# Will this change to a Trainium2 kernel pass its check?

The kernel runs 3 model parts in a row (qwen306, citri, f5) on the 8 cores of one Trainium2 chip. It is written with Tile and Bass and kept as a source tree under src/, which a build step joins into one file. The check builds it, runs it in the instruction-level simulator with the race detector on, and compares the outputs with a reference. The source before the change passes.

## The change

~~~diff
--- a/src/f5/attention.py
+++ b/src/f5/attention.py
@@ -65,21 +65,24 @@
     rope(0)
     rope(1)
     s.ends_at(bias(2, ready[2], 1.0), f["rsA"])
-    s.pe.need(biased[2])
-    turned = s.pe(turn_blocks(s, ar.bank16(5), [cols(f["qb"][:, 2, :], i) for i in range(QT)]))
-    s.act.need(turned)
-    v = s.act(nc.scalar.copy(f["V"][:].rearrange("p i n -> p (i n)"), ar.bank16(5)[:, 0:512]))
-    s.ends_at(v, f["qb"])
     s.ends_at(out[1], f["t1"], f["t2"], f["turn"], f["cosT"], f["sinT"])
     s.ends_at(biased[2], f["bias"], f["qn"])
-    return out[1], v
+    def values():
+        s.pe.need(biased[2])
+        turned = s.pe(turn_blocks(s, ar.bank16(5), [cols(f["qb"][:, 2, :], i) for i in range(QT)]))
+        s.act.need(turned)
+        v = s.act(nc.scalar.copy(f["V"][:].rearrange("p i n -> p (i n)"), ar.bank16(5)[:, 0:512]))
+        s.ends_at(v, f["qb"])
+        return v
+    return out[1], values
 def attention(k):
     nc, f = k.nc, k.f
     with Section(k, "f5_attention") as s:
-        ready = qkv(k, s)
+        rotated, values = qkv(k, s)
+        ready = [rotated]
         def scores(u, acc):
             i, h = u // 2, 64 * (u % 2)
-            s.pe.need(ready[u > 3])
+            s.pe.need(ready[-1])
             return nc.tensor.matmul(acc[:, 0:512], f["qkT"][h : h + 64, 0, 128 * i : 128 * i + 128], f["qkT"][h : h + 64, 1, :], start=True, stop=True)
         def collect(t, acc):
             for h in (0, 64):
@@ -88,8 +91,9 @@
             return m
         room = lambda u: (k.arena.bank(u % 4), (a.exp.get(u - 4),))
         a = Attention(k, s, [QT] * QT, f, 0, scores, collect, room, dve_brings=lambda t: t % 2 == 0, idle=WARM["step"], depth=3)
-        for _ in a.run():
-            pass
+        for u in a.run():
+            if u == 0:
+                ready.append(values())
         s.ends_at(a.score[7], f["qkT"])
         s.ends_at(a.out[3], f["mS"])
         s.sp.need(a.out[3])
~~~

## Review

The change delays the V transpose and copy of f5_attention into the loop over a.run(). What surrounds the moved instructions in src/f5/attention.py, and which tiles and banks do they touch?

~~~text
$ cat -n src/f5/attention.py | sed -n '1,80p'
1	from concourse import mybir
2	from src.common.attend import Attention
3	from src.common.mm import blocks, chain, cols, turn_blocks
4	from src.common.norm import spread_rstd
5	from src.common.order import Section
6	from src.common.warm import warm
7	from src.f5.setup import scale_weights
8	from src.f5.config import EPS, KT, QT, SCALE, WARM, source
9	ALU, ACT = mybir.AluOpType, mybir.ActivationFunctionType
10	def centre(k):
11	    nc, f, ar = k.nc, k.f, k.arena
12	    with Section(k, "f5_centre") as s:
13	        for i in range(2):
14	            three = slice(3 * i, 3 * i + 3)
15	            m = s.dve(nc.vector.scalar_tensor_tensor(out=f[f"hS{i}"][:], in0=ar.bank(2)[:, 0:64].unsqueeze(1).to_broadcast([128, 3, 64]), scalar=-1.0, in1=k.t["y1T"][:, three, 0:64], op0=ALU.mult, op1=ALU.add))
16	            s.ends_at(m, f[f"hS{i}"])
17	        s.ends_at(m, ar.psum[1], k.t["y1T"])
18	def norm(k):
19	    nc, f, ar = k.nc, k.f, k.arena
20	    with Section(k, "f5_norm") as s:
21	        sq = [s.act(nc.scalar.activation(f["sq"][:, 3 * i : 3 * i + 3, :], f[f"hS{i}"][:], ACT.Square)) for i in range(2)]
22	        wide, m = spread_rstd(k, s, [f["sq"][:, i % 6, :] for i in range(KT)], [sq[i % 6 // 3] for i in range(KT)], 64, 1.0, EPS, 7, f["rs"], f["dg"], WARM["power"], 4)
23	        warm(k, s, WARM["norm"], 4)
24	        s.act.need(m)
25	        m = s.act(nc.scalar.copy(f["rsS"][:], wide))
26	        s.ends_at(m, f["rsS"], f["sq"], ar.psum[3], f["hS0"], f["hS1"])
27	        marks = [s.dve(nc.vector.tensor_scalar(out=f["xb"][:, i, :], in0=k.t["y1T"][:, source(i), 0:64], scalar1=f["mb"][:, i : i + 1], scalar2=None, op0=ALU.add)) for i in range(KT)]
28	        s.ends_at(marks[-1], f["xb"], f["mb"], k.t["y1T"])
29	        scale_weights(k, s)
30	def qkv(k, s):
31	    nc, f, c, ar = k.nc, k.f, k.consts, k.arena
32	    item, loaded = k.stream.use(s, "fqkv")
33	    warm(k, s, WARM["gather"], 5)
34	    s.pe.need(loaded)
35	    rstd = f["rsA"][:].rearrange("p r t -> p (r t)")
36	    biased, out = [], []
37	    def project(j, half):
38	        pairs = [(cols(blocks(item.t, KT)[:, 3 * half + kk, :], j), f[f"hA{half}"][:, :, kk, :]) for kk in range(3)]
39	        return chain(s, ar.bank(j), pairs, first=half == 0, more=half == 0)
40	    def bias(j, m, scale):
41	        s.dve.need(m)
42	        n = s.dve(nc.vector.tensor_tensor(out=f["qn"][:, j, :], in0=ar.bank(j), in1=rstd, op=ALU.mult))
43	        s.act.need(n)
44	        biased.append(s.act(nc.scalar.activation(f["qb"][:, j, :], f["qn"][:, j, :], ACT.Identity, bias=f["bias"][:, j : j + 1], scale=scale)))
45	        return n
46	    def rope(j):
47	        s.pe.need(biased[j])
48	        m = s.pe(nc.tensor.matmul(ar.bank(3 + j), f["turn"][:], f["qb"][:, j, :], start=True, stop=True))
49	        s.dve.need(biased[j])
50	        a = s.dve(nc.vector.tensor_tensor(out=f["t1"][:, j, :], in0=f["qb"][:, j, :], in1=f["cosT"][:], op=ALU.mult))
51	        s.dve.need(m)
52	        b = s.dve(nc.vector.tensor_tensor(out=f["t2"][:, j, :], in0=ar.bank(3 + j), in1=f["sinT"][:], op=ALU.mult))
53	        s.dve.need(a, b)
54	        out.append(s.dve(nc.vector.tensor_tensor(out=f["qkT"][:, j, :], in0=f["t1"][:, j, :], in1=f["t2"][:, j, :], op=ALU.add)))
55	    first = [project(j, 0) for j in range(3)][-1]
56	    s.ends_at(s.pe(first), f["hA0"])
57	    ready = [s.pe(project(j, 1)) for j in range(2)]
58	    s.sp.need(ready[0])
59	    k.stream.pump(s, "fdown1")
60	    ready.append(s.pe(project(2, 1)))
61	    k.stream.free(s, "fqkv", ready[2])
62	    s.ends_at(ready[2], f["hA1"])
63	    bias(0, ready[0], 1.0)
64	    bias(1, ready[1], SCALE)
65	    rope(0)
66	    rope(1)
67	    s.ends_at(bias(2, ready[2], 1.0), f["rsA"])
68	    s.pe.need(biased[2])
69	    turned = s.pe(turn_blocks(s, ar.bank16(5), [cols(f["qb"][:, 2, :], i) for i in range(QT)]))
70	    s.act.need(turned)
71	    v = s.act(nc.scalar.copy(f["V"][:].rearrange("p i n -> p (i n)"), ar.bank16(5)[:, 0:512]))
72	    s.ends_at(v, f["qb"])
73	    s.ends_at(out[1], f["t1"], f["t2"], f["turn"], f["cosT"], f["sinT"])
74	    s.ends_at(biased[2], f["bias"], f["qn"])
75	    return out[1], v
76	def attention(k):
77	    nc, f = k.nc, k.f
78	    with Section(k, "f5_attention") as s:
79	        ready = qkv(k, s)
80	        def scores(u, acc):
~~~

The moved code reads f["qb"], writes bank16(5) and f["V"]. Candidate hazards: bank 5 shared with the accumulators of Attention, readers of V before its copy, ends_at order, and scores on banks 0 to 3 without waiting. How does Attention.run order scores, values and its yields?

~~~text
$ cat -n src/common/attend.py | sed -n '1,80p'
1	from src.common.softmax import RowStats, exp_rows, normalize
2	from src.common.warm import warm
3	class Attention:
4	    def __init__(self, k, s, keys, tensors, stats, scores, collect, room=None, ahead=lambda u: True, dve_brings=lambda t: False, idle=0, depth=1):
5	        self.k, self.s, self.keys = k, s, keys
6	        self.prob = tensors["prob0"], tensors["prob1"]
7	        self.probT, self.v, self.stat = (tensors[n] for n in ("probT", "V", "stat"))
8	        self.emit, self.collect, self.room, self.ahead, self.dve_brings, self.idle = scores, collect, room or self.pairs, ahead, dve_brings, idle
9	        self.resumed, self.depth = False, depth
10	        self.rows = RowStats(self.stat[:, stats:], 2 * len(keys))
11	        self.score, self.exp, self.norm, self.turned, self.back, self.mixed, self.out, self.acc, self.chunks = ({} for _ in range(9))
12	    def p(self, u):
13	        return self.prob[u // 2 % 2][:, u % 2, 0 : 128 * self.keys[u // 2]]
14	    def pairs(self, u):
15	        return self.k.arena.psum[u % 2], (self.exp.get(u - 2),)
16	    def scores(self, u):
17	        self.acc[u], ready = self.room(u)
18	        self.s.pe.need(*ready)
19	        self.score[u] = self.s.pe(self.emit(u, self.acc[u]))
20	    def softmax(self, u):
21	        acc = self.acc[u][:, 0 : 128 * self.keys[u // 2]]
22	        self.exp[u] = exp_rows(self.k, self.s, self.rows, u, acc, self.p(u), self.score.get(u), self.turned.get(u // 2 - 2))
23	    def normalize(self, t):
24	        self.norm[t] = normalize(self.k, self.s, self.rows, 2 * t, [self.p(2 * t), self.p(2 * t + 1)], [self.exp.get(2 * t), self.exp.get(2 * t + 1)])
25	    def turn(self, t):
26	        s, chunks = self.s, []
27	        s.pe.need(self.norm.get(t))
28	        for b in range(0, self.keys[t], 4):
29	            bank = self.k.arena.bank16(4 + b // 4)
30	            s.pe.need(*(self.back[o][b // 4] for o in (t - 1, t - 2) if o in self.back and len(self.back[o]) > b // 4))
31	            for kt in range(b, min(b + 4, self.keys[t])):
32	                for h in range(2):
33	                    at = 256 * (kt - b) + 128 * h
34	                    m = self.k.nc.tensor.transpose(bank[:, at : at + 128], self.prob[t % 2][:, h, 128 * kt : 128 * kt + 128], self.k.consts.ident[:])
35	            chunks.append(s.pe(m))
36	        warm(self.k, s, self.idle, 7)
37	        self.turned[t], self.chunks[t] = chunks[-1], chunks
38	    def bring(self, t):
39	        nc, s, self.back[t] = self.k.nc, self.s, []
40	        for b in range(0, self.keys[t], 4):
41	            on_dve = b == 0 and (self.dve_brings(t) or t > len(self.keys) - 3)
42	            mover = s.dve if on_dve else s.act
43	            mover.need(self.chunks[t][b // 4] if t in self.chunks else None, self.mixed.get(t - 2))
44	            end = min(b + 4, self.keys[t])
45	            dst, src = self.probT[:, t % 2, 256 * b : 256 * end], self.k.arena.bank16(4 + b // 4)[:, 0 : 256 * (end - b)]
46	            self.back[t].append(mover(nc.vector.tensor_copy(dst, src) if on_dve else nc.scalar.copy(dst, src)))
47	    def values(self, t):
48	        s, acc = self.s, self.k.arena.bank(6)[:, 0:256]
49	        s.pe.need(self.out.get(t - 1))
50	        for kt in range(self.keys[t]):
51	            s.pe.need(self.back[t][kt // 4] if t in self.back else None)
52	            m = self.k.nc.tensor.matmul(acc, self.v[:, kt, :], self.probT[:, t % 2, 256 * kt : 256 * kt + 256], start=kt == 0, stop=kt == self.keys[t] - 1)
53	        self.mixed[t] = s.pe(m)
54	        warm(self.k, s, self.idle, 7)
55	        s.act.need(self.mixed[t])
56	        self.out[t] = self.collect(t, acc)
57	    def behind(self, t, h):
58	        if t > 0:
59	            self.turn(t - 1) if h else self.normalize(t - 1)
60	        if t > 1:
61	            self.values(t - 2) if h else self.bring(t - 2)
62	    def run(self):
63	        n = len(self.keys)
64	        for u in range(2 * n):
65	            for v in range(u, u + 1 + self.depth):
66	                if v < 2 * n and v not in self.acc and (v == u or self.ahead(v)):
67	                    self.scores(v)
68	            self.softmax(u)
69	            self.behind(u // 2, u % 2)
70	            yield u
71	        self.normalize(n - 1)
72	        self.bring(n - 2)
73	        self.turn(n - 1)
74	        self.bring(n - 1)
75	        self.values(n - 2)
76	        self.values(n - 1)
77	        last = n - 1
78	        self.lists(self.turned[last], *self.prob, self.k.consts.ident)
79	        self.lists(self.mixed[last], self.probT, self.v, self.k.arena.psum[2])
80	        self.lists(self.norm[last], self.stat)
~~~

Line 5 of attention.py imports Section from src/common/order.py. How does need turn into a wait or an order, and does ends_at depend on when it is called?

~~~text
$ cat -n src/common/order.py | sed -n '1,70p'
1	from typing import NamedTuple
2	class Mark(NamedTuple):
3	    lane: object
4	    n: int
5	class Lane:
6	    def __init__(self, engine, sem):
7	        self.engine, self.sem, self.n, self.seen = engine, sem, 0, {}
8	    def __call__(self, inst):
9	        inst.then_inc(self.sem, 1)
10	        self.n += 1
11	        return Mark(self, self.n)
12	    def need(self, *marks):
13	        for m in marks:
14	            if m is not None and self.seen.get(m.lane, 0) < m.n:
15	                self.engine.wait_ge(m.lane.sem, m.n)
16	                self.seen[m.lane] = m.n
17	class Section:
18	    def __init__(self, kit, name):
19	        self.kit, self.name, nc = kit, name, kit.nc
20	        self.pe = Lane(nc.tensor, kit.sems["pe"])
21	        self.act = Lane(nc.scalar, kit.sems["act"])
22	        self.dve = Lane(nc.vector, kit.sems["dve"])
23	        self.pool = Lane(nc.gpsimd, kit.sems["pool"])
24	        self.sp = Lane(nc.sync, kit.sems["sp"])
25	        self.dmas, self.ends, self.done = {}, {}, {}
26	    def __enter__(self):
27	        self.guard = self.kit.tc.tile_critical(name=self.name, done=self.done)
28	        self.guard.__enter__()
29	        return self
30	    def dma(self, sem, out, in_, engine=None):
31	        lane = self.dmas.setdefault(id(sem), Lane(None, sem))
32	        (engine or self.kit.nc.sync).dma_start(out=out, in_=in_).then_inc(sem, 16)
33	        lane.n += 16
34	        return Mark(lane, lane.n)
35	    def ends_at(self, mark, *tensors):
36	        for t in tensors:
37	            self.ends[id(t)] = (t, mark)
38	    def __exit__(self, *exc):
39	        if exc[0] is None:
40	            for t, mark in self.ends.values():
41	                self.done.setdefault((mark.lane.sem, mark.n), []).append(t[:])
42	            for lane in (self.pe, self.act, self.dve, self.pool, self.sp, *self.dmas.values()):
43	                if lane.n:
44	                    self.done.setdefault((lane.sem, lane.n), [])
45	        return self.guard.__exit__(*exc)
~~~

The lines shown of src/f5/attention.py stopped at line 80. What do collect, room and the rest of attention do, and which banks do they use after the loop?

~~~text
$ cat -n src/f5/attention.py | sed -n '76,130p'
76	def attention(k):
77	    nc, f = k.nc, k.f
78	    with Section(k, "f5_attention") as s:
79	        ready = qkv(k, s)
80	        def scores(u, acc):
81	            i, h = u // 2, 64 * (u % 2)
82	            s.pe.need(ready[u > 3])
83	            return nc.tensor.matmul(acc[:, 0:512], f["qkT"][h : h + 64, 0, 128 * i : 128 * i + 128], f["qkT"][h : h + 64, 1, :], start=True, stop=True)
84	        def collect(t, acc):
85	            for h in (0, 64):
86	                dst = f["mS"][h : h + 64, 2 * t : 2 * t + 2, :].rearrange("p s t -> p (s t)")
87	                m = s.act(nc.scalar.copy(dst, acc[h : h + 64, 2 * h : 2 * h + 128]))
88	            return m
89	        room = lambda u: (k.arena.bank(u % 4), (a.exp.get(u - 4),))
90	        a = Attention(k, s, [QT] * QT, f, 0, scores, collect, room, dve_brings=lambda t: t % 2 == 0, idle=WARM["step"], depth=3)
91	        for _ in a.run():
92	            pass
93	        s.ends_at(a.score[7], f["qkT"])
94	        s.ends_at(a.out[3], f["mS"])
95	        s.sp.need(a.out[3])
96	        k.stream.pump(s, "fdown3")
~~~

The lines so far showed scores(2) writing bank 2 in new code after a wait on out[1] alone, while line 42 reads bank 2 on DVE after out[1]. Also open: SBUF overlaps of qb, V, prob0 and stat. Where are these tiles placed?

~~~text
$ grep -rnE '"(qb|qn|V|prob0|prob1|probT|stat|rsA|qkT|bias|mS|t1|t2)"|depth=|WARM =' src/f5
src/f5/config.py:8:WARM = {"square": 4, "power": 4, "norm": 6, "gather": 8, "step": 2, "mix": 16}
src/f5/setup.py:74:        m = s.dve(nc.vector.tensor_scalar(out=f["bias"][:, j : j + 1], in0=acc[:, j : j + 1], scalar1=c.col(f"f5_b_{n}"), scalar2=scale, op0=ALU.add, op1=ALU.mult))
src/f5/setup.py:75:    s.ends_at(m, f["bias"], k.arena.psum[1], c.cols[2])
src/f5/plan.py:18:    "bias": (59296, [P, 3], F32),
src/f5/plan.py:28:    "rsA": (2048, [P, 8, 64], F32),
src/f5/plan.py:30:    "qn": (36864, [P, 3, 512], F32),
src/f5/plan.py:31:    "qb": (16384, [P, 3, 512], BF16),
src/f5/plan.py:32:    "t1": (59392, [P, 2, 512], BF16),
src/f5/plan.py:33:    "t2": (61440, [P, 2, 512], BF16),
src/f5/plan.py:34:    "qkT": (63488, [P, 2, 512], BF16),
src/f5/plan.py:35:    "V": (65536, [P, 4, 128], BF16),
src/f5/plan.py:38:    "probT": (24576, [P, 2, 1024], BF16),
src/f5/plan.py:39:    "stat": (28672, [P, 32], F32),
src/f5/plan.py:40:    "mS": (28800, [P, 8, 64], BF16),
src/f5/attention.py:35:    rstd = f["rsA"][:].rearrange("p r t -> p (r t)")
src/f5/attention.py:42:        n = s.dve(nc.vector.tensor_tensor(out=f["qn"][:, j, :], in0=ar.bank(j), in1=rstd, op=ALU.mult))
src/f5/attention.py:44:        biased.append(s.act(nc.scalar.activation(f["qb"][:, j, :], f["qn"][:, j, :], ACT.Identity, bias=f["bias"][:, j : j + 1], scale=scale)))
src/f5/attention.py:48:        m = s.pe(nc.tensor.matmul(ar.bank(3 + j), f["turn"][:], f["qb"][:, j, :], start=True, stop=True))
src/f5/attention.py:50:        a = s.dve(nc.vector.tensor_tensor(out=f["t1"][:, j, :], in0=f["qb"][:, j, :], in1=f["cosT"][:], op=ALU.mult))
src/f5/attention.py:52:        b = s.dve(nc.vector.tensor_tensor(out=f["t2"][:, j, :], in0=ar.bank(3 + j), in1=f["sinT"][:], op=ALU.mult))
src/f5/attention.py:54:        out.append(s.dve(nc.vector.tensor_tensor(out=f["qkT"][:, j, :], in0=f["t1"][:, j, :], in1=f["t2"][:, j, :], op=ALU.add)))
src/f5/attention.py:67:    s.ends_at(bias(2, ready[2], 1.0), f["rsA"])
src/f5/attention.py:69:    turned = s.pe(turn_blocks(s, ar.bank16(5), [cols(f["qb"][:, 2, :], i) for i in range(QT)]))
src/f5/attention.py:71:    v = s.act(nc.scalar.copy(f["V"][:].rearrange("p i n -> p (i n)"), ar.bank16(5)[:, 0:512]))
src/f5/attention.py:72:    s.ends_at(v, f["qb"])
src/f5/attention.py:73:    s.ends_at(out[1], f["t1"], f["t2"], f["turn"], f["cosT"], f["sinT"])
src/f5/attention.py:74:    s.ends_at(biased[2], f["bias"], f["qn"])
src/f5/attention.py:83:            return nc.tensor.matmul(acc[:, 0:512], f["qkT"][h : h + 64, 0, 128 * i : 128 * i + 128], f["qkT"][h : h + 64, 1, :], start=True, stop=True)
src/f5/attention.py:86:                dst = f["mS"][h : h + 64, 2 * t : 2 * t + 2, :].rearrange("p s t -> p (s t)")
src/f5/attention.py:90:        a = Attention(k, s, [QT] * QT, f, 0, scores, collect, room, dve_brings=lambda t: t % 2 == 0, idle=WARM["step"], depth=3)
src/f5/attention.py:93:        s.ends_at(a.score[7], f["qkT"])
src/f5/attention.py:94:        s.ends_at(a.out[3], f["mS"])
~~~

The attend.py lines showed softmax calling exp_rows with the score mark. Which engines run exp_rows and which waits do they take, and can ACT or DVE wait on something behind the moved transposes?

~~~text
$ cat -n src/common/softmax.py | sed -n '1,60p'
1	from concourse import mybir
2	ALU, ACT, AX = mybir.AluOpType, mybir.ActivationFunctionType, mybir.AxisListType
3	class RowStats:
4	    def __init__(self, ap, n):
5	        self.nm, self.total, self.rinv = (ap[:, n * i : n * i + n] for i in range(3))
6	def exp_rows(k, s, st, u, scores, p, written, p_free):
7	    col = lambda ap: ap[:, u : u + 1]
8	    s.dve.need(written)
9	    m = s.dve(k.nc.vector.tensor_reduce(out=col(st.nm), in_=scores, axis=AX.X, op=ALU.max, negate=True))
10	    s.act.need(m, p_free)
11	    return s.act(k.nc.scalar.activation(p, scores, ACT.Exp, bias=col(st.nm), accum_out=col(st.total)))
12	def normalize(k, s, st, u, blocks, ready):
13	    nc, n = k.nc, len(blocks)
14	    s.dve.need(*ready)
15	    m = s.dve(nc.vector.reciprocal(out=st.rinv[:, u : u + n], in_=st.total[:, u : u + n]))
16	    s.dve.need(m)
17	    for j, p in enumerate(blocks):
18	        m = s.dve(nc.vector.tensor_scalar(out=p, in0=p, scalar1=st.rinv[:, u + j : u + j + 1], scalar2=None, op0=ALU.mult))
19	    return m
~~~

The grep gave offsets for most tiles but no prob0 or prob1 line. Where do prob0 and prob1 lie against qb and qn in src/f5/plan.py?

~~~text
$ cat -n src/f5/plan.py | sed -n '1,60p'
1	from src.common.arena import BF16, F32, P
2	from src.f5.config import PARTS, WIDE
3	KEPT = {
4	    "turn": (5504, [P, P], BF16),
5	    "cosT": (6144, [P, 512], BF16),
6	    "sinT": (7168, [P, 512], BF16),
7	}
8	TABLE = {
9	    "cnat": (74240, [P, 2, 4, 32], BF16),
10	    "c32": (66048, [32, 2, 512], BF16),
11	    "spread": (68096, [32, P], BF16),
12	    "th": (58880, [P, 8], F32),
13	    "sc16": (58912, [P, 8], BF16),
14	    "modS": (58944, [P, 6], F32),
15	    "mod": (58976, [P, 48], F32),
16	    "mod1": (59168, [P, 16], F32),
17	    "mb": (59232, [P, 16], F32),
18	    "bias": (59296, [P, 3], F32),
19	    "rs": (59328, [P, 1], F32),
20	    "sh16": (59360, [P, 8], BF16),
21	    "wt": (59392, [P, 384], F32),
22	    "xb": (0, [P, 8, 64], F32),
23	    "cen": (2048, [P, 8, 64], F32),
24	    "nrm": (4096, [P, 8, 64], F32),
25	    "sq": (6144, [P, 8, 64], BF16),
26	    **{f"hS{i}": (7168 + 384 * i, [P, 3, 64], BF16) for i in range(2)},
27	    "rsS": (7936, [P, 64], F32),
28	    "rsA": (2048, [P, 8, 64], F32),
29	    **{f"hA{i}": (22880 + 3072 * i, [P, 8, 3, 64], BF16) for i in range(2)},
30	    "qn": (36864, [P, 3, 512], F32),
31	    "qb": (16384, [P, 3, 512], BF16),
32	    "t1": (59392, [P, 2, 512], BF16),
33	    "t2": (61440, [P, 2, 512], BF16),
34	    "qkT": (63488, [P, 2, 512], BF16),
35	    "V": (65536, [P, 4, 128], BF16),
36	    "dg": (70912, [P, 64], F32),
37	    **{f"prob{i}": (20480 + 2048 * i, [P, 2, 512], BF16) for i in range(2)},
38	    "probT": (24576, [P, 2, 1024], BF16),
39	    "stat": (28672, [P, 32], F32),
40	    "mS": (28800, [P, 8, 64], BF16),
41	    "mA": (29824, [P, 8, 64], BF16),
42	    "x2": (30848, [P, 8, 64], F32),
43	    "h2": (66816, [P, 8, 64], BF16),
44	    "hid": (67840, [P, 16, 64], BF16),
45	    "y2T": (69888, [P, 8, 64], BF16),
46	    "x16": (71168, [P, 8, 64], BF16),
47	    **{f"y2all{i}": (36864 + 4096 * i, [64, 8, WIDE], BF16) for i in range(PARTS)},
48	}
49	def loads(ins):
50	    def cut(k, a=0, b=None):
51	        return lambda t: t[:].rearrange("p (k n) -> p k n", k=k)[:, :, a:b]
52	    def rows(w):
53	        return w.rearrange("(k p) n -> p k n", p=P)
54	    out = [(f"fmod{j}", 3072, [(cut(4), rows(ins["f5_w_mod"][512 * j : 512 * (j + 1), :]))]) for j in range(2)]
55	    out.append(("fqkv", 3072, [(cut(8, 128 * j, 128 * (j + 1)), rows(ins[f"f5_w_{n}"])) for j, n in enumerate("qkv")]))
56	    out += [(f"fwo{j}", 4096, [(cut(4), rows(ins["f5_w_o"][512 * j : 512 * (j + 1), :]))]) for j in range(2)]
57	    out += [(f"fup{j}", 4096, [(cut(8), rows(ins["f5_w_up"][:, 512 * j : 512 * (j + 1)]))]) for j in range(4)]
58	    out += [(f"fdown{j}", 4096, [(cut(4), rows(ins["f5_w_down"][512 * j : 512 * (j + 1), :]))]) for j in range(4)]
59	    return out
~~~

The race detector's rules for PSUM are not shown yet. Do the docs pages say how unordered accesses to PSUM and critical sections are treated?

~~~text
$ grep -rnE 'race detector|[Rr]ace.*(PSUM|bank)|critical' docs
(library or docs, not printed)
~~~

plan.py put prob0 at 20480 and qb at 16384 with 3072 bytes, ending at 19456, so these two do not overlap. The docs grep pointed to 02-tile.md lines 118 to 155: does Tile order the body itself?

~~~text
$ cat -n docs/trainium-docs/programming-models/02-tile.md | sed -n '116,165p'
(library or docs, not printed)
~~~

The docs grep also pointed to 02-psum.md lines 189 and 206. Is a matmul write racing a Vector read of the same bank reported?

~~~text
$ cat -n docs/trainium-docs/memories/02-psum.md | sed -n '180,212p'
(library or docs, not printed)
~~~

02-tile.md says Tile adds no waits between the instructions of such a body, and 02-psum.md says the detector reports two unordered engines on one bank and quadrant. Bank 2 has no wait in the new order. Which result does the check report?

## Verdict

1. The change moves the V transposes, with PE's wait on biased[2], behind the first yield of Attention.run. Depth 3 emits scores 0 to 3 before that yield (attend.py lines 64 to 70).
2. Before: the PE waited for biased[2] (attention.py line 68) ahead of all scores. ACT made biased[2] after waiting for the DVE read of bank 2 (lines 42 to 44), so scores(2) could overwrite bank 2.
3. Now: scores 0 to 3 wait for ready[-1] = out[1]. The DVE issues out[1] in rope(1), before bias(2) reads bank 2 (line 67). room(2) gives bank 2 and exp.get(-2), which is None. Lane.need adds no other wait, and Tile adds none between the body's instructions. The matmul of scores(2) and the DVE read of bank 2 are unordered. This hazard should fire.
4. Bank 3 and bank 4: their rope reads precede out[1] on DVE; closed. Bank 5: turn with keys 4 uses bank 4, values bank 6, step warming bank 7; closed.
5. V: scores(4) on PE waits for v before any values matmul; closed.
6. SBUF: qb spans 16384 to 19456, prob0 starts at 20480. stat overlaps hA1, but the DVE reduce of exp_rows follows bias(2), which waited for ready[2]; closed.
7. Deadlock: the transposes wait for biased[2], which needs ready[2] and work issued earlier; closed.

Forecast: data race.

## The check

~~~text
tile_stack_qwen306_citri_f5.py: 34 modules, 1764 lines
E   concourse.bass_interp.WorkerRaceCondition: Worker process crashed during simulation: 1 (exit code 1), 2 (exit code 1), 4 (exit code 1), 6 (exit code 1), 7 (exit code 1), 8 (exit code 1)
E   Worker 1 raised bass_rust.PsumBankConflict: PSUM bank conflict (core 0): PE WRITE(pair1) and the earlier DVE READ(pair1) both use PSUM bank 2, partitions 0-31, and nothing orders them: the earlier instruction is DVE instruction #390 and engine PE is only synchronized with DVE instructions through #389. Two engines may not access one 2048-byte PSUM bank within the same 32-partition quadrant at the same time, reads included and whether or not their bytes overlap (here partitions 0-127 on DVE and 0-127 on PE): the bank is one single-ported RAM per partition and the hardware does not arbitrate. On trn2 the NEFF runs to completion and NRT reports TRAINIUM_NC_ERROR_TYPE_PSUM_COLLISION (NRT_EXEC_COMPLETED_WITH_ERR, code 1004), a colliding read can return corrupted data and a colliding Activation or DVE write is mostly dropped; measured for every pairing of a PE write, an Activation read or write and a DVE read or write in one block, clean across quadrants and across banks. Order the two with a semaphore wait, or put them on different banks. (neuron-cc's scheduler fences such pairs, in a
E   Prior Instruction I-7194 : DVE TensorTensor out=[dt.float32@timed_kernel/f_qn_221_set+1024:[[1536, 128], [1, 512]]] in=[dt.float32@pair1_set:[[1024, 128], [1, 512]], dt.float32@timed_kernel/f_rsA_218_set:[[512, 128], [1, 512]]] op=AluOpType.mult  update:S[lane_dve]++1 layer=timed_kernel
E   Current Instruction I-7200 :  PE Matmult out=[dt.float32@pair1_set:[[1024, 128], [1, 512]]] in=[dt.bfloat16@timed_kernel/f_qkT_225_set+512:[[1024, 64], [1, 512]], dt.bfloat16@timed_kernel/f_qkT_225_set+128:[[1024, 64], [1, 128]]] start_tensor_calc=True stop_tensor_calc=True tile_size=(64, 128) tile_position=(0, 0)  update:S[lane_pe]++1 layer=timed_kernel
E   Prior READ AP: PhysicalAccessPattern(ap=[[1024, 128], [1, 512]], offset=0, dtype=dt.float32, dynamic_ap_info=None, memref='pair1', memsetref='pair1_set', shape_register=None, bass_ap=None)
E   Current WRITE AP: PhysicalAccessPattern(ap=[[1024, 128], [1, 512]], offset=0, dtype=dt.float32, dynamic_ap_info=None, memref='pair1', memsetref='pair1_set', shape_register=None, bass_ap=None)
E   Prior Instruction Traceback:
E     File "test_sim_stack_qwen306_citri_f5.py", line 1161, in test_tile_stack_qwen306_citri_f5
E       _rtest()
E     File "test_sim_stack_qwen306_citri_f5.py", line 867, in test_tile_stack_qwen306_citri_f5
E       _ret = tile_stack_qwen306_citri_f5_kernel(tc, ins, outs)
E     File "src/main.py:12, in tile_stack_qwen306_citri_f5_kernel
E       schedule__run(common_kit__Kit(tc, ins, outs, stack))
E     File "src/schedule.py:33, in schedule__run
E       schedule__f5(k)
E     File "src/schedule.py:77, in schedule__f5
E       f5_attention__attention(k)
E     File "src/f5/attention.py:81, in f5_attention__attention
E       rotated, values = f5_attention__qkv(k, s)
E     File "src/f5/attention.py:67, in f5_attention__qkv
E       s.ends_at(bias(2, ready[2], 1.0), f["rsA"])
E     File "src/f5/attention.py:42, in bias
E       n = s.dve(nc.vector.tensor_tensor(out=f["qn"][:, j, :], in0=ar.bank(j), in1=rstd, op=f5_attention__ALU.mult))
E   Current Instruction Traceback:
E     File "test_sim_stack_qwen306_citri_f5.py", line 1161, in test_tile_stack_qwen306_citri_f5
E       _rtest()
E     File "test_sim_stack_qwen306_citri_f5.py", line 867, in test_tile_stack_qwen306_citri_f5
E       _ret = tile_stack_qwen306_citri_f5_kernel(tc, ins, outs)
E     File "src/main.py:12, in tile_stack_qwen306_citri_f5_kernel
E       schedule__run(common_kit__Kit(tc, ins, outs, stack))
E     File "src/schedule.py:33, in schedule__run
E       schedule__f5(k)
E     File "src/schedule.py:77, in schedule__f5
E       f5_attention__attention(k)
E     File "src/f5/attention.py:94, in f5_attention__attention
E       for u in a.run():
E     File "src/common/attend.py:67, in run
E       self.scores(v)
E     File "src/common/attend.py:19, in scores
E       self.score[u] = self.s.pe(self.emit(u, self.acc[u]))
E     File "src/f5/attention.py:86, in scores
E       return nc.tensor.matmul(acc[:, 0:512], f["qkT"][h : h + 64, 0, 128 * i : 128 * i + 128], f["qkT"][h : h + 64, 1, :], start=True, stop=True)
E   (The other workers' errors are in this exception's `raised`, and on stderr.)
1 failed
~~~

## Finding the cause

The check reported PsumBankConflict on PSUM bank 2, between the DVE read of line 42, called from line 67, and the PE matmul of scores. Does a wait of scores(2) alone on that DVE read let the kernel pass while scores 0 and 1 still start early?

The message names a PE write and the earlier DVE read of pair1, bank 2: DVE instruction 390, with PE synchronized through 389 only. The read is the multiplication at line 42, called by bias(2) at line 67 of src/f5/attention.py, after out[1] of rope(1) on DVE. The write is the scores matmul, emitted at src/common/attend.py line 67; scores(2) gets bank 2 from room, whose exp.get(-2) is None. Its one other wait is ready[-1], still out[1] before the first yield. Formerly PE waited for biased[2], which follows the read through ACT's wait, ahead of all scores. The change moved that s.pe.need(biased[2]) into values(), which runs after scores 0 to 3, and so removed the order.

~~~diff
--- a/src/f5/attention.py
+++ b/src/f5/attention.py
@@ -64,7 +64,8 @@
     bias(1, ready[1], SCALE)
     rope(0)
     rope(1)
-    s.ends_at(bias(2, ready[2], 1.0), f["rsA"])
+    read = bias(2, ready[2], 1.0)
+    s.ends_at(read, f["rsA"])
     s.ends_at(out[1], f["t1"], f["t2"], f["turn"], f["cosT"], f["sinT"])
     s.ends_at(biased[2], f["bias"], f["qn"])
     def values():
@@ -74,11 +75,11 @@
         v = s.act(nc.scalar.copy(f["V"][:].rearrange("p i n -> p (i n)"), ar.bank16(5)[:, 0:512]))
         s.ends_at(v, f["qb"])
         return v
-    return out[1], values
+    return out[1], read, values
 def attention(k):
     nc, f = k.nc, k.f
     with Section(k, "f5_attention") as s:
-        rotated, values = qkv(k, s)
+        rotated, read, values = qkv(k, s)
         ready = [rotated]
         def scores(u, acc):
             i, h = u // 2, 64 * (u % 2)
@@ -89,7 +90,7 @@
                 dst = f["mS"][h : h + 64, 2 * t : 2 * t + 2, :].rearrange("p s t -> p (s t)")
                 m = s.act(nc.scalar.copy(dst, acc[h : h + 64, 2 * h : 2 * h + 128]))
             return m
-        room = lambda u: (k.arena.bank(u % 4), (a.exp.get(u - 4),))
+        room = lambda u: (k.arena.bank(u % 4), (a.exp.get(u - 4), read if u == 2 else None))
         a = Attention(k, s, [QT] * QT, f, 0, scores, collect, room, dve_brings=lambda t: t % 2 == 0, idle=WARM["step"], depth=3)
         for u in a.run():
             if u == 0:
~~~

The check should pass. PE waits for the DVE read of bank 2 before scores(2), scores 0 and 1 keep their early start, and V is still turned after scores 3 and awaited by scores 4. No new cycle arises, since the read waits for ready[2] and earlier DVE work.

~~~text
tile_stack_qwen306_citri_f5.py: 34 modules, 1765 lines
Relative error of output 0 in the simulator: 3.079e-03
Relative error of output 1 in the simulator: 3.588e-03
Relative error of output 2 in the simulator: 4.451e-03
1 passed
~~~

The fix was run again with one part left out at a time (lines of the changed kernel):
- src/f5/attention.py:67: needed; without it: E   NameError: name 'read' is not defined
- src/f5/attention.py:77: needed; without it: E   ValueError: not enough values to unpack (expected 3, got 2)
- src/f5/attention.py:81: needed; without it: E   ValueError: too many values to unpack (expected 2)
- src/f5/attention.py:92: needed; without it: E   concourse.bass_interp.WorkerRaceCondition: Worker process crashed during simulation: 1 (exit code 1), 2 (exit code 1), 3 (exit code 1), 4 (exit code 1), 5 (exit code 1), 6 (exit code 1), 7 (exit c

## Why

In src/f5/attention.py the change moved s.pe.need(biased[2]) into values(), which is called after Attention.run in src/common/attend.py has emitted scores 0 to 3. That wait had also kept the matmul of scores(2), which writes PSUM bank 2 (pair1), behind the DVE read of bank 2 in bias(2). What remained was the wait for out[1], which DVE issues before that read. The changed kernel raised PsumBankConflict: the read was DVE instruction #390, PE was synchronized through #389. With the read's mark added to the waits of scores(2), the check passed; with that change of room left out, it raised WorkerRaceCondition again. In these runs the order on bank 2 held where PE, before scores(2), waited for the mark of bias(2)'s read or one behind it, and failed where its wait stopped at out[1].

Read before the verdict: src/f5/attention.py:1-80, src/common/attend.py:1-80, src/common/order.py:1-70, src/f5/attention.py:76-130, src/common/softmax.py:1-60, src/f5/plan.py:1-60, docs/trainium-docs/programming-models/02-tile.md:116-165, docs/trainium-docs/memories/02-psum.md:180-212.
